# Will this change to a Trainium2 kernel pass its check?

The kernel runs 3 model parts in a row (bertb, ebf, cerebras) on the 8 cores of one Trainium2 chip. It is written with Tile and Bass and kept as a source tree under src/, which a build step joins into one file. The check builds it, runs it in the instruction-level simulator with the race detector on, and compares the outputs with a reference. The source before the change passes.

## The change

~~~diff
--- a/src/bertb/load.py
+++ b/src/bertb/load.py
@@ -10,7 +10,7 @@
     return Vectors(w, "bh", specs, w.nc.scalar)
 def turn_head_vectors(w, vec):
     vec.turn(w.arena.ring(7))
-    vec.scaled("b_q scaled", "b_q", 2, SCALE)
+    vec.scaled("b_q", 2, SCALE)
 def vectors(w):
     keys = ("b_o", "g_a", "b_a", "b_up", "b_down", "g_m", "b_m")
     return Vectors(w, "b", [(key, w.ins["bertb_" + key][:], 128) for key in keys], w.nc.scalar)
--- a/src/bertb/qkv.py
+++ b/src/bertb/qkv.py
@@ -1,5 +1,5 @@
 from src.bertb.config import BLOCKS, CHUNKS, DIM, HALF, HEADS, KEY_TILES, PART, SCALE, SEGMENTS, TOKENS
-from src.common.linear import chain
+from src.common.linear import act_out, chain
 from src.common.world import Act, Alu, F32, at
 PARTS = ((0, 128, (0, 1)), (128, 192, (2,)))
 class Heads:
@@ -23,7 +23,7 @@
             chain(nc, out[:hi - lo, :], [(w_k[:, k, lo:hi], self.x_t[:, k, a:b]) for k in range(BLOCKS)])
             for n, h in enumerate(heads):
                 rows = slice(DIM * n, DIM * n + DIM)
-                nc.scalar.activation(self.k[h][:DIM, a:b], out[rows, :], Act.Identity, bias=self.vec.col("b_k", part, DIM * n, DIM * n + DIM))
+                act_out(self.w, self.k[h][:DIM, a:b], out[rows, :], self.vec.col("b_k", part, DIM * n, DIM * n + DIM))
     def queries(self, part):
         lo, hi, heads = PARTS[part]
         w_q, nc = self.w.stream["b.wq"], self.w.nc
@@ -34,8 +34,8 @@
             chain(nc, out[:hi - lo, :], [(w_q[:, k, lo:hi], view(k)) for k in range(BLOCKS)])
             for n, h in enumerate(heads):
                 rows = slice(DIM * n, DIM * n + DIM)
-                nc.scalar.activation(self.q[h][:DIM, 80 * r:80 * r + 320], out[rows, :], Act.Identity,
-                                     bias=self.vec.col("b_q scaled", part, DIM * n, DIM * n + DIM), scale=SCALE)
+                bias = self.vec.col("scaled b_q", part, DIM * n, DIM * n + DIM)
+                act_out(self.w, self.q[h][:DIM, 80 * r:80 * r + 320], out[rows, :], bias, SCALE)
     def values(self, t):
         out = self.ring.tile([128, HEADS * DIM])
         chain(self.w.nc, out[:], [(self.x_t[:, k, 128 * t:128 * (t + 1)], self.w.stream["b.wv"][:, k, :]) for k in range(BLOCKS)])
--- a/src/cerebras/config.py
+++ b/src/cerebras/config.py
@@ -6,10 +6,10 @@
 HIDDEN_BLOCKS = HIDDEN // 8 // 128
 GROUP = 384
 QUERIES = 128
+SCALE = -0.088388348
 class Attention:
     name, heads, dim, keys = NAME, 3, 128, TOKENS
     tile, tiles = 128, 1
     turn = 2
     blocks = (0, 128), (128, 256), (256, 384)
-    scale = -0.088388348
 
--- a/src/cerebras/qkv.py
+++ b/src/cerebras/qkv.py
@@ -1,5 +1,5 @@
-from src.cerebras.config import BLOCKS, GROUP, QUERIES, TOKENS, Attention
-from src.common.linear import add_out, chain, copy_out
+from src.cerebras.config import BLOCKS, GROUP, QUERIES, TOKENS, SCALE
+from src.common.linear import act_out, add_out, chain, copy_out
 from src.common.world import at
 def qkv(w, h, vec):
     nc = w.nc
@@ -17,7 +17,7 @@
         view = lambda b: h[:, b, :].rearrange("p (r i) -> p r i", r=8)[:, :, at(half * 16, 16)]
         out = ring.tile([128, QUERIES])
         chain(nc, out[:], [(w_q[:, b, c], view(b)) for b in range(BLOCKS)])
-        add_out(w, queries[:, n, :], out[:], vec.col("b_q", n), Attention.scale)
+        act_out(w, queries[:, n, :], out[:], vec.col("scaled b_q", n), SCALE)
     for t in range(2):
         out = ring.tile([128, GROUP])
         chain(nc, out[:], [(h[:, b, 128 * t:128 * (t + 1)], w_v[:, b, :]) for b in range(BLOCKS)])
--- a/src/common/linear.py
+++ b/src/common/linear.py
@@ -22,10 +22,12 @@
         w.nc.vector.tensor_copy(out, in_)
     else:
         w.nc.scalar.activation(out, in_, Act.Identity)
-def add_out(w, out, in_, bias, scale=1.0):
+def add_out(w, out, in_, bias):
     w.turn += 1
-    if w.turn % 2 or scale != 1.0:
-        w.nc.vector.tensor_scalar(out, in_, bias, scale, Alu.add, Alu.mult)
+    if w.turn % 2:
+        w.nc.vector.tensor_scalar(out, in_, bias, None, Alu.add)
     else:
-        w.nc.scalar.activation(out, in_, Act.Identity, bias=bias)
+        act_out(w, out, in_, bias)
+def act_out(w, out, in_, bias, scale=1.0):
+    w.nc.scalar.activation(out, in_, Act.Identity, bias=bias, scale=scale)
 
--- a/src/common/order.py
+++ b/src/common/order.py
@@ -5,6 +5,14 @@
 def run(steps):
     for _ in steps:
         pass
+class Kept:
+    def __init__(self, steps):
+        self.steps = self._keep(steps)
+    def _keep(self, steps):
+        self.result = yield from steps
+    def finish(self):
+        run(self.steps)
+        return self.result
 def together(main, side, per=1):
     for _ in main:
         for _ in range(per):
--- a/src/common/vectors.py
+++ b/src/common/vectors.py
@@ -1,5 +1,5 @@
 from src.common.world import Alu, BF16, F32
-SPARE = 2
+SPARE = 3
 class Vectors:
     def __init__(self, w, name, specs, queue):
         self.w, self.name, self.first, self.stages = w, name, {}, []
@@ -23,10 +23,10 @@
             turned = ring.tile([128, used], BF16)
             self.w.nc.tensor.transpose(turned[:], stage[:used, :], self.w.identity[:used, :used])
             self.w.nc.vector.tensor_copy(self.columns[:, base:base + used], turned[:])
-    def scaled(self, key, source, n, factor):
-        a, b = self.first[source], self.free
+    def scaled(self, key, n, factor):
+        a, b = self.first[key], self.free
         self.w.nc.vector.tensor_scalar(self.columns[:, b:b + n], self.columns[:, a:a + n], factor, None, Alu.mult)
-        self.first[key], self.free = b, b + n
+        self.first["scaled " + key], self.free = b, b + n
     def col(self, key, k=0, low=0, high=128):
         c = self.first[key] + k
         return self.columns[low:high, c:c + 1]
--- a/src/ebf/config.py
+++ b/src/ebf/config.py
@@ -8,10 +8,10 @@
 PIECE = 17
 QUERIES = 8 * SEGMENTS * PIECE
 PAD = 1
+SCALE = -0.125
 class Attention:
     name, heads, dim, keys = NAME, 3, 64, TOKENS
     tile, tiles = 102, 4
     turn = 6
     blocks = (0, 128), (128, 192)
-    scale = -0.125
 
--- a/src/ebf/gate.py
+++ b/src/ebf/gate.py
@@ -1,4 +1,4 @@
-from src.common.linear import chain
+from src.common.linear import chain, project
 from src.common.norm import affine, normalize
 from src.common.world import Act, Alu
 from src.ebf.config import BLOCKS, GATE_BLOCKS, NEAR, REACH, SEGMENTS, SPAN, TAPS, WIDE
@@ -33,8 +33,8 @@
                 half = self.halves[m // WIDE][:, m % WIDE, :].rearrange("p (s i) -> p s i", s=SEGMENTS)
                 self.w.nc.scalar.activation(half, out[:, i, :, :], Act.Gelu_apprx_tanh, bias=self.vec.col("b_in", m))
         return self.halves
-def contract(w, halves, diag, mask, vec, pair, ring):
-    nc, w_out = w.nc, w.stream["e.wout"]
+def convolve(w, halves, diag, mask, vec, ring):
+    nc = w.nc
     keep, u = halves
     yield from normalize(w, "e2", ring, u[:], u[:])
     for b in range(WIDE):
@@ -43,29 +43,26 @@
             yield
     for c in (slice(0, REACH), slice(WIDTH - REACH, WIDTH)):
         nc.vector.tensor_tensor(u[:, :, c], u[:, :, c], mask[:, None, c].broadcast_to([128, WIDE, REACH]), Alu.mult)
+    yield
     prod = w.arena.tile("e.prod", [128, WIDE, SEGMENTS, NEAR])
-    yield
     for lo in range(0, WIDE, 4):
         out = ring.tile([128, 4, SEGMENTS, NEAR])
         for b in range(lo, lo + 4):
             spans = u[:, b, :].rearrange("p (s i) -> p s i", s=SEGMENTS)
             chain(nc, out[:, b - lo, :, :], [(diag[:, WIDE * j + b, :], spans[:, :, j:j + NEAR]) for j in range(TAPS)])
-            if b % 2:
-                yield
+            yield
         for b in range(lo, lo + 4):
             nc.vector.tensor_tensor(prod[:, b, :, :], out[:, b - lo, :, :], near(keep[:, b, :]), Alu.mult)
         yield
+    return prod
+def contract(w, prod, mask, vec, pair, ring):
+    w_out = w.stream["e.wout"]
     def done(blocks, out):
         for i, m in enumerate(blocks):
-            nc.vector.scalar_tensor_tensor(
+            w.nc.vector.scalar_tensor_tensor(
                 pair[:, BLOCKS + m, :, :], out[:, i, :].rearrange("p (s i) -> p s i", s=SEGMENTS),
                 vec.col("b_out", m), near(mask[:]), Alu.add, Alu.mult)
     flat = lambda b: prod[:, b, :, :].rearrange("p s i -> p (s i)")
     pairs = lambda m: [(w_out[:, k, 128 * m:128 * (m + 1)], flat(k)) for k in range(WIDE)]
-    for m in range(0, BLOCKS, 2):
-        out = ring.tile([128, 2, SEGMENTS * NEAR])
-        for i in range(2):
-            chain(nc, out[:, i, :], pairs(m + i))
-            yield
-        done((m, m + 1), out)
+    project(w, ring, BLOCKS, SEGMENTS * NEAR, pairs, done)
 
--- a/src/ebf/qkv.py
+++ b/src/ebf/qkv.py
@@ -1,7 +1,7 @@
 from concourse import bass
-from src.common.linear import add_out, chain, copy_out
+from src.common.linear import act_out, chain, copy_out
 from src.common.world import at
-from src.ebf.config import BLOCKS, PAD, PIECE, QUERIES, SEGMENTS, TOKENS, Attention
+from src.ebf.config import BLOCKS, PAD, PIECE, QUERIES, SEGMENTS, TOKENS, SCALE
 PARTS = ((0, 128, ""), (128, 192, " c"))
 def windows(base):
     return bass.AP(tensor=base.tensor, offset=base.offset, ap=[base.ap[0], [32, 8], [256, SEGMENTS], [1, PIECE]])
@@ -21,7 +21,7 @@
             out = ring.tile([128, 384])
             chain(nc, out[:m, :], [(w_k[:, k, lo:hi], ha[:, k, PAD + c:PAD + c + 384]) for k in range(BLOCKS)])
             for at64 in range(0, m, 64):
-                add_out(w, heads.k[2 * n + at64 // 64][:64, c:c + 384], out[at64:at64 + 64, :], vec.col("b_k" + part, 0, at64, at64 + 64))
+                act_out(w, heads.k[2 * n + at64 // 64][:64, c:c + 384], out[at64:at64 + 64, :], vec.col("b_k" + part, 0, at64, at64 + 64))
             yield
     h = w.half(nc.tensor)
     for n, (lo, hi, part) in enumerate(PARTS):
@@ -31,7 +31,7 @@
         pieces = lambda ap: ap.rearrange("p (n j) -> p n j", j=PIECE)
         for at64 in range(0, m, 64):
             to = pieces(heads.q[2 * n + at64 // 64][:64, :])[:, :, ::-1]
-            add_out(w, to, pieces(out[at64:at64 + 64, :]), vec.col("b_q" + part, 0, at64, at64 + 64), Attention.scale)
+            act_out(w, to, pieces(out[at64:at64 + 64, :]), vec.col("scaled b_q", n, at64, at64 + 64), SCALE)
         yield
     for t in range(TOKENS // 128):
         out = ring.tile([128, 192])
--- a/src/schedule.py
+++ b/src/schedule.py
@@ -15,10 +15,12 @@
 from src.cerebras import plan as c_plan
 from src.cerebras import proj as c_proj
 from src.cerebras import qkv as c_qkv
+from src.cerebras.config import SCALE as C_SCALE
 from src.common import consts
 from src.common import inboxes
 from src.common.arena import Arena
 from src.common.exchange import Meeting
+from src.common.order import Kept
 from src.common.order import run as run_rest
 from src.common.pipeline import Pipelines
 from src.common.stream import Stream
@@ -33,6 +35,7 @@
 from src.ebf import plan as e_plan
 from src.ebf import proj as e_proj
 from src.ebf import qkv as e_qkv
+from src.ebf.config import SCALE as E_SCALE
 from src.ebf.config import MERGE_TAPS, NEAR, SEGMENTS, TAPS, WIDE
 PE, ACT, DVE, POOL = (getattr(mybir.EngineType, name) for name in ("PE", "Activation", "DVE", "Pool"))
 def run(tc, ins, outs):
@@ -76,7 +79,9 @@
     w.meeting = Meeting(w, inboxes.FIRST)
     recv = b_attention.attention(w, heads, head_vec, maxima)
     e_vec.turn(w.arena.ring(2))
+    e_vec.scaled("b_q", 2, E_SCALE)
     c_vec.turn(w.arena.ring(2))
+    c_vec.scaled("b_q", 3, C_SCALE)
     w.warm(3.4, 3)
     x1 = b_tokens.first(w, recv, own, b_vec)
     w.stream.advance("b.proj")
@@ -102,17 +107,17 @@
     ha = e_hand_in.all_tokens(w, every, e_vec)
     w.stream.advance("e.qkv")
     pair = w.arena.tile("e.pair", [128, WIDE, SEGMENTS, NEAR])
-    filler = e_gate.contract(w, halves, diag.tile, mask, e_vec, pair, w.arena.ring(6, 7))
+    gate = Kept(e_gate.convolve(w, halves, diag.tile, mask, e_vec, w.arena.ring(6, 7)))
     for n, _ in enumerate(e_qkv.qkv(w, heads, ha, e_vec, w.arena.ring(0, 1, 2, 3, 4, 5))):
         if n >= 2:
-            next(filler)
+            next(gate.steps)
         next(making, None)
         next(making, None)
     w.stream.advance("e.att")
-    recv = e_attention.attention(w, heads, w.stream["e.bias"], e_vec, filler)
+    recv = e_attention.attention(w, heads, w.stream["e.bias"], e_vec, gate.steps)
     run_rest(diag3.make(w.nc.gpsimd, 8, WIDE))
-    run_rest(filler)
-    w.warm(3, 0)
+    e_gate.contract(w, gate.finish(), mask, e_vec, pair, w.arena.ring(6, 7))
+    w.warm(0.6, 0)
     xm = e_merge.residual(w, y, e_vec)
     e_proj.proj(w, recv, mask, e_vec, pair)
     w.stream.advance("e.gate")
~~~

## Review

The diff raises SPARE from 2 to 3 and calls scaled on e_vec and c_vec, each of which writes extra columns after the turned vectors. What do the lines of src/common/vectors.py show about how columns, free and SPARE are sized, and which key names the attribute first holds?

~~~text
$ cat -n src/common/vectors.py | sed -n '1,40p'
1	from src.common.world import Alu, BF16, F32
2	SPARE = 2
3	class Vectors:
4	    def __init__(self, w, name, specs, queue):
5	        self.w, self.name, self.first, self.stages = w, name, {}, []
6	        rows = 0
7	        for group in _groups(specs):
8	            used = sum(n for *_, n in group)
9	            stage = w.arena.tile(name + ".rows", [128, 128], copy=len(self.stages) % 2)
10	            if any(width < 128 for _, _, width, _ in group):
11	                w.nc.vector.memset(stage[:used, :], 0.0)
12	            at = 0
13	            for key, v, width, n in group:
14	                queue.dma_start(out=stage[at:at + n, :width], in_=v.rearrange("(n p) -> n p", p=width))
15	                self.first[key] = rows + at
16	                at += n
17	            self.stages.append((stage, rows, used))
18	            rows += used
19	        self.free = rows
20	        self.columns = w.arena.tile(name + ".vec", [128, rows + SPARE], F32)
21	    def turn(self, ring):
22	        for stage, base, used in self.stages:
23	            turned = ring.tile([128, used], BF16)
24	            self.w.nc.tensor.transpose(turned[:], stage[:used, :], self.w.identity[:used, :used])
25	            self.w.nc.vector.tensor_copy(self.columns[:, base:base + used], turned[:])
26	    def scaled(self, key, source, n, factor):
27	        a, b = self.first[source], self.free
28	        self.w.nc.vector.tensor_scalar(self.columns[:, b:b + n], self.columns[:, a:a + n], factor, None, Alu.mult)
29	        self.first[key], self.free = b, b + n
30	    def col(self, key, k=0, low=0, high=128):
31	        c = self.first[key] + k
32	        return self.columns[low:high, c:c + 1]
33	def _groups(specs):
34	    groups, used = [[]], 0
35	    for key, v, width in specs:
36	        n = v.shape[0] // width
37	        if used + n > 128:
38	            groups.append([])
39	            used = 0
40	        groups[-1].append((key, v, width, n))
~~~

Lines 19 to 29 show that columns holds rows + SPARE columns and scaled copies n adjacent columns from first[source], so e_vec.scaled("b_q", 2, ...) needs the two parts of b_q to be neighbours. Which lines of src/ name b_q, .scaled( or Vectors(, and in which order are the specs of ebf and cerebras listed?

~~~text
$ grep -rnE 'b_q|\.scaled\(|Vectors\(|Attention\.scale|\.scale\b|add_out|\.vec"|b_k' src
src/ebf/plan.py:18:    Item("e.vec", 1024, "b.in", "e.mlp"),
src/ebf/attention.py:2:from src.common.linear import add_out
src/ebf/attention.py:11:            add_out(w, mix_t[b][:, m * t:m * (t + 1)], turned[:n, b, :], vec.col("b_v" + " c" * b, 0, 0, n))
src/ebf/load.py:10:    for key in ("b_q", "b_k", "b_v"):
src/ebf/load.py:14:    return Vectors(w, "e", specs, w.nc.gpsimd)
src/ebf/qkv.py:2:from src.common.linear import add_out, chain, copy_out
src/ebf/qkv.py:24:                add_out(w, heads.k[2 * n + at64 // 64][:64, c:c + 384], out[at64:at64 + 64, :], vec.col("b_k" + part, 0, at64, at64 + 64))
src/ebf/qkv.py:34:            add_out(w, to, pieces(out[at64:at64 + 64, :]), vec.col("b_q" + part, 0, at64, at64 + 64), Attention.scale)
src/main.py:8:    for key in ("b_q", "b_k", "b_v"):
src/schedule.py:7:from src.bertb import qkv as b_qkv
src/schedule.py:60:    heads = b_qkv.Heads(w, head_vec)
src/schedule.py:68:    own = b_qkv.own_tokens(w, x_t, b_vec)
src/common/norm.py:46:    norm.scale(rstd, c if out is None else out, form)
src/common/vectors.py:20:        self.columns = w.arena.tile(name + ".vec", [128, rows + SPARE], F32)
src/common/linear.py:25:def add_out(w, out, in_, bias, scale=1.0):
src/cerebras/plan.py:15:    Item("c.vec", 512, "b.in", "c.down"),
src/cerebras/attention.py:3:from src.common.linear import add_out
src/cerebras/attention.py:9:            add_out(w, mix_t[:, b, :], turned[:, b, :], vec.col("b_v", b))
src/cerebras/load.py:9:    keys = ("b_q", "b_k", "b_v", "g_a", "b_a", "b_o", "g_m", "b_m", "b_up", "b_down")
src/cerebras/load.py:10:    return Vectors(w, "c", [(key, i(key)[:], 128) for key in keys], w.nc.gpsimd)
src/cerebras/qkv.py:2:from src.common.linear import add_out, chain, copy_out
src/cerebras/qkv.py:16:        add_out(w, keys[:, n, :], out[:], vec.col("b_k", n))
src/cerebras/qkv.py:20:        add_out(w, queries[:, n, :], out[:], vec.col("b_q", n), Attention.scale)
src/bertb/tokens.py:28:        norms[h].scale(rstd[:, PART * h:PART * (h + 1)], z[h][:])
src/bertb/plan.py:15:    Item("bh.vec", 64, "b.in", "b.att"),
src/bertb/plan.py:17:    Item("b.vec", 512, "b.in", "e.in"),
src/bertb/load.py:8:    for key in ("b_q", "b_k", "b_v"):
src/bertb/load.py:10:    return Vectors(w, "bh", specs, w.nc.scalar)
src/bertb/load.py:13:    vec.scaled("b_q scaled", "b_q", 2, SCALE)
src/bertb/load.py:16:    return Vectors(w, "b", [(key, w.ins["bertb_" + key][:], 128) for key in keys], w.nc.scalar)
src/bertb/qkv.py:26:                nc.scalar.activation(self.k[h][:DIM, a:b], out[rows, :], Act.Identity, bias=self.vec.col("b_k", part, DIM * n, DIM * n + DIM))
src/bertb/qkv.py:38:                                     bias=self.vec.col("b_q scaled", part, DIM * n, DIM * n + DIM), scale=SCALE)
~~~

The grep shows Items of 64 bytes for bh.vec, 1024 for e.vec and 512 for c.vec, and src/ebf/load.py line 10 as a loop over b_q, b_k and b_v. Which order and which widths do b_q and its second part have there, and how many columns result?

~~~text
$ cat -n src/ebf/load.py | sed -n '1,30p'
1	import numpy as np
2	from concourse import bass, mybir
3	from src.common.vectors import Vectors
4	from src.common.world import Alu, BF16, at
5	from src.ebf.config import PIECE, REACH, SEGMENTS, SPAN, TOKENS, WIDE
6	SIX = ("g_a", "b_a", "b_o", "g_g", "b_g", "b_out", "b_merge", "g_m", "b_m", "b_mdown")
7	def vectors(w):
8	    i = lambda key: w.ins["ebf_" + key]
9	    specs = []
10	    for key in ("b_q", "b_k", "b_v"):
11	        specs += [(key, i(key)[0:128], 128), (key + " c", i(key)[128:192], 64)]
12	    specs += [(key, i(key)[:], 128) for key in (*SIX, "b_in", "g_s", "b_s", "b_mup")]
13	    specs += [(key, i(key).rearrange("j n -> (j n)"), 128) for key in ("taps", "merge_taps")]
14	    return Vectors(w, "e", specs, w.nc.gpsimd)
15	def mask(w):
16	    table = np.ones((8, SEGMENTS, SPAN), mybir.dt.np(BF16))
17	    table[0, 0, :REACH] = 0
18	    table[7, SEGMENTS - 1, -REACH:] = 0
19	    source = w.nc.inline_tensor(table.reshape(8, SEGMENTS * SPAN), name="e_mask_table")
20	    out = w.arena.tile("e.mask", [128, SEGMENTS * SPAN])
21	    row = source[at(w.rank(w.nc.gpsimd), 1), :].flatten()
22	    w.nc.gpsimd.dma_start(out=out[:], in_=row.partition_broadcast(128))
23	    return out
24	SHIFTED = 1328
25	def shifted_bias(w):
26	    nc = w.nc
27	    n = 2 * TOKENS - 1
28	    padded = nc.dram_tensor("e_bias_rows", [3, n + 2], BF16)
29	    shifted = nc.dram_tensor("e_bias_shifted", [12, SHIFTED], BF16)
30	    rows = w.arena.tile("e.rawbias", [3, n + 2])
~~~

The grep of b_q and Vectors printed Item("c.vec", 512, ...) at line 15 of src/cerebras/plan.py and left the placing of c.vec unshown. Which Items stand next to c.vec, and over which stages do they live?

~~~text
$ cat -n src/cerebras/plan.py | sed -n '1,50p'
1	from src.cerebras.config import OUT_PARTS
2	from src.common.arena import Item
3	from src.common.norm import items as norm_items
4	from src.common.stream import Load
5	LOADS = [
6	    Load("c.wk", "cerebras_w_k", 1536, 384, "e.qkv", "c.qkv"),
7	    Load("c.wq", "cerebras_w_q", 1536, 384, "e.qkv", "c.qkv"),
8	    Load("c.wv", "cerebras_w_v", 1536, 384, "e.gate", "c.qkv"),
9	    Load("c.wo", "cerebras_w_o", 384, 1536, "e.gate", "c.proj"),
10	    Load("c.wup", "cerebras_w_up", 1536, 768, "c.qkv", "c.up"),
11	    Load("c.wdown", "cerebras_w_down", 768, 1536, "c.qkv", "c.down"),
12	]
13	ITEMS = [load.item() for load in LOADS] + [
14	    Item("c.rows", 256, "b.in", "b.proj", 2),
15	    Item("c.vec", 512, "b.in", "c.down"),
16	    Item("c.mask", 512, "b.in", "c.att"),
17	    Item("c.mine", 384, "c.in", "c.in"),
18	    Item("c.every", 3072, "e.merge", "c.in"),
19	    Item("c.h", 6144, "c.in", "c.qkv"),
20	    Item("c.xb", 1536, "c.in", "c.proj"),
21	    Item("c.q", 768, "c.qkv", "c.att"),
22	    Item("c.k", 1536, "c.qkv", "c.att"),
23	    Item("c.v", 1536, "c.qkv", "c.att"),
24	    Item("c.s", 1024, "c.att", "c.att", 2),
25	    Item("c.p", 512, "c.att", "c.att", 3),
26	    Item("c.pt", 512, "c.att", "c.att", 2),
27	    Item("c.stat", 16, "c.att", "c.att", 5),
28	    Item("c.mix", 768, "c.att", "c.att", 2),
29	    Item("c.mixT", 768, "c.att", "c.proj"),
30	    Item("c.part", 3072, "c.proj", "c.proj"),
31	    Item("c.recv", 3072, "e.merge", "c.proj"),
32	    Item("c.x1", 768, "c.proj", "c.down"),
33	    Item("c.x1b", 1536, "c.proj", "c.down"),
34	    Item("c.mine2", 768, "c.proj", "c.proj"),
35	    Item("c.every2", 6144, "e.merge", "c.up"),
36	    Item("c.hid", 3072, "c.up", "c.down"),
37	]
38	for norm in (
39	    ("c1", "c.in", "c.in", 6, 32),
40	    ("c2", "c.proj", "c.proj", 12, 32),
41	):
42	    ITEMS += norm_items(*norm)
43	for n, (lo, hi) in enumerate(OUT_PARTS):
44	    ITEMS += [Item(f"c.part2{n}", 512 * (hi - lo), "c.down", "c.down"), Item(f"c.recv2{n}", 512 * (hi - lo), "e.merge", "c.down")]
45	    ITEMS += [Item(f"c.y{n}", 64 * (hi - lo), "c.down", "c.down"), Item(f"c.all{n}", 512 * (hi - lo), "c.down", "c.down")]
~~~

Lines 10 to 11 of src/ebf/load.py place b_q and b_q c as neighbours, the second of width 64, so columns a and a+1 serve n of 0 and 1; cerebras/plan.py keeps c.vec from b.in to c.down with 512 bytes. cerebras/plan.py line 2 imports Item from src/common/arena.py: how does tile check the size of a tile against its Item, and what does ring give?

~~~text
$ cat -n src/common/arena.py | sed -n '20,99p'
20	        return index(self.first) <= index(other.last) and index(other.first) <= index(self.last)
21	def layout(items):
22	    life = lambda i: index(i.last) - index(i.first) + 1
23	    orders = [lambda i, p=p: (-i.bytes() * life(i) ** p, index(i.first)) for p in (0, 0.25, 0.5, 0.75, 1, 1.5, 2)]
24	    orders += [lambda i, n=n: (i.bytes() < n, -life(i), -i.bytes()) for n in (2048, 4096, 8192, 16384)]
25	    orders += [lambda i, n=n: (i.bytes() < n, index(i.first), -i.bytes()) for n in (2048, 4096, 8192, 16384)]
26	    plans = [_first_fit(sorted(items, key=key)) for key in orders]
27	    dice = Random(1)
28	    for _ in range(TRIES):
29	        if min(plan[0] for plan in plans) <= SBUF_BYTES:
30	            break
31	        p = dice.random()
32	        shaken = {item.name: item.bytes() * life(item) ** p * (1 + dice.random()) for item in items}
33	        plans.append(_first_fit(sorted(items, key=lambda i: -shaken[i.name])))
34	    top, offsets = min(plans, key=lambda plan: plan[0])
35	    assert top <= SBUF_BYTES, f"the plan needs {top} bytes"
36	    for item in items:
37	        item.offset = offsets[item.name]
38	    return {item.name: item for item in items}
39	def _first_fit(items):
40	    placed, offsets, top = [], {}, 0
41	    for item in items:
42	        at = 0
43	        for other in sorted((o for o in placed if o.meets(item)), key=lambda o: offsets[o.name]):
44	            if at + item.bytes() <= offsets[other.name]:
45	                break
46	            at = max(at, offsets[other.name] + other.bytes())
47	        offsets[item.name] = at
48	        top = max(top, at + item.bytes())
49	        placed.append(item)
50	    return top, offsets
51	class Arena:
52	    def __init__(self, world, stack, items):
53	        self.items = layout(items)
54	        assert len(self.items) == len(items)
55	        self.pool = stack.enter_context(world.tc.sbuf_pool(name="arena", bufs=1))
56	        self.banks = stack.enter_context(world.tc.psum_pool(name="banks", bufs=1))
57	        self.made = 0
58	    def tile(self, name, shape, dtype=BF16, copy=0):
59	        item = self.items[name]
60	        size = 4 if dtype == F32 else 2
61	        for n in shape[1:]:
62	            size *= n
63	        assert size <= item.size and copy < item.copies, (name, size, item.size)
64	        self.made += 1
65	        step = -(-item.size // ALIGN) * ALIGN
66	        return self.pool.tile(shape, dtype, offset=item.offset + copy * step, name=f"{name.replace('.', '_')}_{self.made}")
67	    def ring(self, *starts):
68	        return Ring(self, starts)
69	class Ring:
70	    def __init__(self, arena, starts):
71	        self.arena, self.starts, self.turn = arena, starts, 0
72	    def tile(self, shape, dtype=F32):
73	        start = self.starts[self.turn % len(self.starts)]
74	        self.turn += 1
75	        self.arena.made += 1
76	        return self.arena.banks.tile(shape, dtype, offset=start * BANK, name=f"bank{start}_{self.arena.made}")
~~~

Lines 58 to 66 of src/common/arena.py place a tile at its Item's fixed offset and assert its size, and the diff alters no Item, so only the column counts decide for vec. The diff defines SCALE in src/ebf/config.py and src/cerebras/config.py while bertb imports its own SCALE: how does src/build.py keep equal names of joined modules apart?

~~~text
$ cat -n src/build.py | sed -n '1,80p'
1	"""Joins the modules under src/ into the graded kernel file: python src/build.py [output file].
2	
3	The modules import each other as usual, by full path: "from src.common.arena import place", "from src.common import arena".
4	The walk starts at src/main.py. In the joined file each module's top-level names get the module's path as a prefix, so two
5	modules may use the same name. Not supported: "import *", imports of src modules inside a function, look-ups of a
6	module's names by string (globals(), getattr on a module), assignments to another module's names.
7	"""
8	import ast
9	import json
10	import sys
11	from pathlib import Path
12	
13	SRC = Path(__file__).resolve().parent
14	NAME = (SRC / "NAME").read_text().strip()
15	FUNCS = (ast.FunctionDef, ast.AsyncFunctionDef, ast.Lambda)
16	COMPS = (ast.ListComp, ast.SetComp, ast.DictComp, ast.GeneratorExp)
17	
18	
19	def path_of(module):
20	    return SRC.parent / (module.replace(".", "/") + ".py")
21	
22	
23	def bound(nodes):
24	    """Names that these statements bind in their own scope."""
25	    out, todo = set(), list(nodes)
26	    while todo:
27	        n = todo.pop()
28	        if isinstance(n, (ast.FunctionDef, ast.AsyncFunctionDef, ast.ClassDef)):
29	            out.add(n.name)
30	        elif isinstance(n, (ast.Import, ast.ImportFrom)):
31	            out |= {(a.asname or a.name).split(".")[0] for a in n.names}
32	        elif isinstance(n, COMPS):
33	            todo += [x for x in ast.walk(n) if isinstance(x, ast.NamedExpr)]
34	        elif not isinstance(n, ast.Lambda):
35	            if isinstance(n, ast.Name) and not isinstance(n.ctx, ast.Load):
36	                out.add(n.id)
37	            if isinstance(n, (ast.ExceptHandler, ast.MatchAs, ast.MatchStar)) and n.name:
38	                out.add(n.name)
39	            todo += ast.iter_child_nodes(n)
40	    return out
41	
42	
43	class Module:
44	    def __init__(self, name):
45	        self.name, self.text = name, path_of(name).read_text()
46	        self.tree = ast.parse(self.text, str(path_of(name)))
47	        self.prefix = "" if name == "src.main" else name.removeprefix("src.").replace(".", "_") + "__"
48	        self.names, self.modules, self.drop, self.edits, self.strong, self.futures = {}, {}, [], [], set(), []
49	        for n in ast.walk(self.tree):
50	            ours = isinstance(n, ast.ImportFrom) and (n.level or (n.module or "").split(".")[0] == "src")
51	            ours = ours or isinstance(n, ast.Import) and any(a.name.split(".")[0] == "src" for a in n.names)
52	            if ours and (n not in self.tree.body or getattr(n, "level", 0)):
53	                sys.exit(f"{path_of(name)}:{n.lineno}: import src modules at the top of the file, by full path")
54	            if ours:
55	                self.drop.append(n)
56	                for a in n.names:
57	                    if isinstance(n, ast.Import):
58	                        if not a.asname:
59	                            sys.exit(f"{path_of(name)}:{n.lineno}: write 'import {a.name} as x'")
60	                        self.modules[a.asname] = a.name
61	                    elif path_of(f"{n.module}.{a.name}").exists():
62	                        self.modules[a.asname or a.name] = f"{n.module}.{a.name}"
63	                    else:
64	                        self.names[a.asname or a.name] = (n.module, a.name, n.lineno)
65	            elif isinstance(n, ast.ImportFrom) and n.module == "__future__":
66	                self.drop.append(n)
67	        self.own = bound(n for n in self.tree.body if n not in self.drop)
68	        self.imports = list(dict.fromkeys([m for m, _, _ in self.names.values()] + list(self.modules.values())))
69	
70	    def resolve(self, name, at):
71	        if name in self.own:
72	            return self.name, self.prefix + name
73	        if name not in self.names:
74	            sys.exit(f"{at}: {self.name} has no name {name}")
75	        module, there, line = self.names[name]
76	        return load(module).resolve(there, f"{path_of(self.name)}:{line}")
77	
78	    def edit(self, line, col, old, new):
79	        if new != old:
80	            self.edits.append((line, col, old, new))
~~~

The hunk of src/schedule.py moves contract behind the attention and shortens the warm call, and the arena lines show that tiles share SBUF by stage. What does the part of src/schedule.py around these hunks place before and after?

~~~text
$ cat -n src/schedule.py | sed -n '58,132p'
58	    e_vec = e_load.vectors(w)
59	    c_vec = c_load.vectors(w)
60	    heads = b_qkv.Heads(w, head_vec)
61	    heads.x_t = x_t = b_load.turn(w, x)
62	    b_load.turn_head_vectors(w, head_vec)
63	    w.stream.advance("b.qkv")
64	    e_load.position_bias(w, shifted)
65	    heads.keys(0)
66	    heads.queries(0)
67	    b_vec.turn(w.arena.ring(0))
68	    own = b_qkv.own_tokens(w, x_t, b_vec)
69	    maxima = b_attention.Maxima(w, heads)
70	    for part in (heads.keys, heads.queries):
71	        part(1)
72	        maxima.step()
73	    for t in range(KEY_TILES):
74	        heads.values(t)
75	        maxima.step()
76	    w.meeting = Meeting(w, inboxes.FIRST)
77	    recv = b_attention.attention(w, heads, head_vec, maxima)
78	    e_vec.turn(w.arena.ring(2))
79	    c_vec.turn(w.arena.ring(2))
80	    w.warm(3.4, 3)
81	    x1 = b_tokens.first(w, recv, own, b_vec)
82	    w.stream.advance("b.proj")
83	    w.stream.advance("b.up")
84	    mine = e_hand_in.Mine(w)
85	    y = b_tokens.second(w, x1, b_vec, mine.half)
86	    edges, every = e_hand_in.start(w, mine.norm)
87	    span, diag = e_hand_in.Span(w, e_vec), e_load.Diagonals(w, e_vec, "e.diag", "taps", TAPS)
88	    diag3 = e_load.Diagonals(w, e_vec, "e.diag3", "merge_taps", MERGE_TAPS)
89	    span.own(mine.norm)
90	    heads = e_qkv.Heads(w)
91	    making = diag.make(w.nc.vector, 0, 4)
92	    run_rest(diag.make(w.nc.gpsimd, 4, WIDE))
93	    run_rest(diag3.make(w.nc.gpsimd, 0, 8))
94	    w.table(GELU)
95	    expand = e_gate.Expand(w, span.tile, e_vec)
96	    expand.own()
97	    for _ in range(12):
98	        next(making)
99	    span.neighbours(edges)
100	    halves = expand.rest()
101	    w.table(EXP)
102	    ha = e_hand_in.all_tokens(w, every, e_vec)
103	    w.stream.advance("e.qkv")
104	    pair = w.arena.tile("e.pair", [128, WIDE, SEGMENTS, NEAR])
105	    filler = e_gate.contract(w, halves, diag.tile, mask, e_vec, pair, w.arena.ring(6, 7))
106	    for n, _ in enumerate(e_qkv.qkv(w, heads, ha, e_vec, w.arena.ring(0, 1, 2, 3, 4, 5))):
107	        if n >= 2:
108	            next(filler)
109	        next(making, None)
110	        next(making, None)
111	    w.stream.advance("e.att")
112	    recv = e_attention.attention(w, heads, w.stream["e.bias"], e_vec, filler)
113	    run_rest(diag3.make(w.nc.gpsimd, 8, WIDE))
114	    run_rest(filler)
115	    w.warm(3, 0)
116	    xm = e_merge.residual(w, y, e_vec)
117	    e_proj.proj(w, recv, mask, e_vec, pair)
118	    w.stream.advance("e.gate")
119	    w.stream.advance("e.merge")
120	    w.meeting = Meeting(w, inboxes.SECOND)
121	    x2 = e_merge.merge(w, pair, diag3.tile, xm)
122	    y1 = e_mlp.mlp(w, x2, e_vec)
123	    w.table(EXP)
124	    x = y1[:, :, 0:32]
125	    every = c_hand_in.start(w, x)
126	    sent = b_out.send(w, y), e_out.send(w, y1)
127	    h, xb = c_hand_in.finish(w, x, every, c_vec)
128	    w.stream.advance("c.qkv")
129	    q, k, v = c_qkv.qkv(w, h, c_vec)
130	    mix_t = c_attention.attention(w, q, k, v, causal, c_vec)
131	    b_out.store(w, sent[0])
132	    e_out.store(w, sent[1])
~~~

The diff replaces the inline loop of contract with project from src/common/linear.py and adds act_out there. What do the lines of src/common/linear.py show about what project calls, whether it is a generator, and how done receives its blocks?

~~~text
$ cat -n src/common/linear.py | sed -n '1,40p'
1	from src.common.world import Act, Alu
2	def chain(nc, out, pairs):
3	    last = len(pairs) - 1
4	    for i, (lhs, rhs) in enumerate(pairs):
5	        nc.tensor.matmul(out, lhs, rhs, start=i == 0, stop=i == last)
6	def project(w, ring, blocks, width, pairs, done):
7	    for _ in projecting(w, ring, blocks, width, pairs, done):
8	        pass
9	def projecting(w, ring, blocks, width, pairs, done, per=0):
10	    per = per or 512 // width
11	    for first in range(0, blocks, per):
12	        group = range(first, min(first + per, blocks))
13	        out = ring.tile([128, len(group), width])
14	        for i, m in enumerate(group):
15	            chain(w.nc, out[:, i, :], pairs(m))
16	            if m == group[-1]:
17	                done(group, out)
18	            yield
19	def copy_out(w, out, in_):
20	    w.turn += 1
21	    if w.turn % 2:
22	        w.nc.vector.tensor_copy(out, in_)
23	    else:
24	        w.nc.scalar.activation(out, in_, Act.Identity)
25	def add_out(w, out, in_, bias, scale=1.0):
26	    w.turn += 1
27	    if w.turn % 2 or scale != 1.0:
28	        w.nc.vector.tensor_scalar(out, in_, bias, scale, Alu.add, Alu.mult)
29	    else:
30	        w.nc.scalar.activation(out, in_, Act.Identity, bias=bias)
~~~

src/build.py line 4 prefixes names per module, so three SCALE do not clash; schedule.py lines 111 to 118 drain filler before e.gate, and linear.py line 10 gives project 512 // width per bank. Left open are the 256 float columns of e.vec, the filler count, warm(0.6, 0) and the lives of e.prod and e.wout: which lines of src/ set these names?

~~~text
$ grep -rnE '^(TAPS|MERGE_TAPS|REACH|NEAR|SPAN|WIDE|BLOCKS|GATE_BLOCKS|SEGMENTS|DIM|HIDDEN|HIDDEN_BLOCKS|ALIGN|WIDTH|PIECE|PAD|KEEP)[ ,].*=|filler|"e\.(prod|wout|mask|pair|u|keep|diag)"|"c\.rows"|def warm|Attention$|e_mlp|b_mup' src
src/ebf/config.py:3:BLOCKS, WIDE, GATE_BLOCKS = 6, 12, 24
src/ebf/config.py:4:SEGMENTS, OWN = 3, 96
src/ebf/config.py:5:REACH, SPAN = 4, 40
src/ebf/config.py:6:NEAR = 34
src/ebf/config.py:7:TAPS, MERGE_TAPS = 7, 3
src/ebf/config.py:8:PIECE = 17
src/ebf/config.py:10:PAD = 1
src/ebf/mlp.py:15:        return nc.scalar.activation(hid[:, m, :], out, Act.Silu, bias=vec.col("b_mup", m))
src/ebf/gate.py:5:WIDTH = SEGMENTS * SPAN
src/ebf/gate.py:37:    nc, w_out = w.nc, w.stream["e.wout"]
src/ebf/gate.py:46:    prod = w.arena.tile("e.prod", [128, WIDE, SEGMENTS, NEAR])
src/ebf/plan.py:11:    Load("e.wout", "ebf_w_out", 1536, 768, "b.up", "e.gate"),
src/ebf/plan.py:20:    Item("e.mask", 240, "b.in", "e.proj"),
src/ebf/plan.py:21:    Item("e.diag", 21504, "e.in", "e.gate"),
src/ebf/plan.py:44:    Item("e.prod", 2448, "e.qkv", "e.gate"),
src/ebf/plan.py:45:    Item("e.pair", 2448, "e.qkv", "e.merge"),
src/ebf/attention.py:4:def attention(w, heads, bias, vec, filler):
src/ebf/attention.py:18:        done, filler,
src/ebf/load.py:12:    specs += [(key, i(key)[:], 128) for key in (*SIX, "b_in", "g_s", "b_s", "b_mup")]
src/ebf/load.py:20:    out = w.arena.tile("e.mask", [128, SEGMENTS * SPAN])
src/ebf/qkv.py:4:from src.ebf.config import BLOCKS, PAD, PIECE, QUERIES, SEGMENTS, TOKENS, Attention
src/schedule.py:31:from src.ebf import mlp as e_mlp
src/schedule.py:87:    span, diag = e_hand_in.Span(w, e_vec), e_load.Diagonals(w, e_vec, "e.diag", "taps", TAPS)
src/schedule.py:104:    pair = w.arena.tile("e.pair", [128, WIDE, SEGMENTS, NEAR])
src/schedule.py:105:    filler = e_gate.contract(w, halves, diag.tile, mask, e_vec, pair, w.arena.ring(6, 7))
src/schedule.py:108:            next(filler)
src/schedule.py:112:    recv = e_attention.attention(w, heads, w.stream["e.bias"], e_vec, filler)
src/schedule.py:114:    run_rest(filler)
src/schedule.py:122:    y1 = e_mlp.mlp(w, x2, e_vec)
src/common/world.py:19:    def warm(self, us, bank):
src/common/arena.py:8:ALIGN = 64
src/common/attend.py:48:def attend(w, cfg, rings, q, k, v, bias, done, filler=iter(())):
src/common/attend.py:62:        next(filler, None)
src/cerebras/config.py:3:BLOCKS, OWN = 12, 32
src/cerebras/config.py:6:HIDDEN_BLOCKS = HIDDEN // 8 // 128
src/cerebras/plan.py:14:    Item("c.rows", 256, "b.in", "b.proj", 2),
src/cerebras/qkv.py:1:from src.cerebras.config import BLOCKS, GROUP, QUERIES, TOKENS, Attention
src/bertb/config.py:2:BLOCKS, HIDDEN_BLOCKS = WIDTH // 128, HIDDEN // 128
src/bertb/config.py:3:SEGMENTS, OWN = 5, 160
~~~

Width is SEGMENTS * NEAR = 3 * 34 = 102, so project takes 512 // 102 = 5 blocks in one tile of 5 * 102 * 4 = 2040 bytes; e.prod, e.wout and e.diag are planned to e.gate, and attend.py line 62 gives next a default. Line 19 of src/common/world.py defines warm: what does warm(0.6, 0) issue, and can its count become zero?

~~~text
$ cat -n src/common/world.py | sed -n '1,60p'
1	from concourse import bass, mybir
2	BF16, F32 = mybir.dt.bfloat16, mybir.dt.float32
3	Act, Alu, Axis = mybir.ActivationFunctionType, mybir.AluOpType, mybir.AxisListType
4	CORES = 8
5	EXP, GELU, SILU = "natural_log_exp_and_others", "gelu_apprx_tanh_and_others", "silu_and_others"
6	ALL = [list(range(CORES))]
7	class World:
8	    def __init__(self, tc, ins, outs):
9	        self.tc, self.nc, self.ins, self.outs = tc, tc.nc, ins, outs
10	        self.turn = 0
11	        self._pid = {}
12	    def read_rank(self):
13	        for engine in (self.nc.tensor, self.nc.vector, self.nc.gpsimd):
14	            self._pid[engine.engine] = engine.partition_id()
15	    def rank(self, engine):
16	        return self._pid[engine.engine]
17	    def table(self, name):
18	        self.nc.scalar.preload_act_table_set(name)
19	    def warm(self, us, bank):
20	        out = self.arena.ring(bank).tile([128, 512])
21	        for _ in range(int(us / 0.27)):
22	            self.nc.tensor.matmul(out[:], self.zeros[:, :128], self.zeros[:], start=True, stop=True)
23	    def half(self, engine):
24	        return self.rank(engine) % 2
25	def at(offset, size):
26	    return bass.ds(offset, size)
~~~

int(0.6 / 0.27) is 2, so warm still writes its bank 0 tile with two matmuls. The width of b_mup is still unread, and src/ebf/plan.py holds the Item of e.vec. Which weight widths and lives of the gate tiles stand there?

~~~text
$ cat -n src/ebf/plan.py | sed -n '1,60p'
1	from src.common.arena import Item
2	from src.common.norm import items as norm_items
3	from src.common.stream import Load
4	LOADS = [
5	    Load("e.wk", "ebf_w_k", 768, 192, "b.proj", "e.qkv"),
6	    Load("e.wq", "ebf_w_q", 768, 192, "b.proj", "e.qkv"),
7	    Load("e.wv", "ebf_w_v", 768, 192, "b.proj", "e.qkv"),
8	    Load("e.win", "ebf_w_in", 768, 3072, "b.proj", "e.in"),
9	    Load("e.woab", "ebf_w_o", 768, 768, "b.up", "e.proj", rows=128, group=192),
10	    Load("e.woc", "ebf_w_o", 768, 768, "b.up", "e.proj", rows=64, group=192, low=128, padded=True),
11	    Load("e.wout", "ebf_w_out", 1536, 768, "b.up", "e.gate"),
12	    Load("e.wmerge", "ebf_w_merge", 1536, 768, "b.down", "e.merge"),
13	    Load("e.wmup", "ebf_w_mup", 768, 1536, "e.qkv", "e.mlp"),
14	    Load("e.wmdown", "ebf_w_mdown", 1536, 768, "e.qkv", "e.mlp"),
15	]
16	ITEMS = [load.item() for load in LOADS] + [
17	    Item("e.rows", 256, "b.in", "b.proj", 2),
18	    Item("e.vec", 1024, "b.in", "e.mlp"),
19	    Item("e.rawbias", 3074, "b.in", "b.in"),
20	    Item("e.mask", 240, "b.in", "e.proj"),
21	    Item("e.diag", 21504, "e.in", "e.gate"),
22	    Item("e.diag3", 9216, "e.in", "e.merge"),
23	    Item("e.bias", 18432, "b.qkv", "e.att"),
24	    Item("e.mine", 1152, "b.down", "e.in"),
25	    Item("e.c", 576, "b.down", "e.in", 2),
26	    Item("e.edge", 288, "e.in", "e.in"),
27	    Item("e.edges", 2304, "b.att", "e.in"),
28	    Item("e.every", 9216, "b.att", "e.in"),
29	    Item("e.ha", 9240, "e.in", "e.qkv"),
30	    Item("e.halo", 288, "e.in", "e.in"),
31	    Item("e.hg", 1440, "e.in", "e.in"),
32	    Item("e.q", 816, "b.down", "e.att", 3),
33	    Item("e.k", 1536, "b.down", "e.att", 3),
34	    Item("e.v", 2304, "b.down", "e.att"),
35	    Item("e.s", 3072, "e.att", "e.att", 2),
36	    Item("e.p", 1536, "e.att", "e.att", 3),
37	    Item("e.pt", 1224, "e.att", "e.att", 2),
38	    Item("e.stat", 16, "e.att", "e.att", 5),
39	    Item("e.mix", 384, "e.att", "e.att", 2),
40	    Item("e.mixT", 816, "e.att", "e.proj", 2),
41	    Item("e.recvab", 816, "b.att", "e.proj"),
42	    Item("e.recvc", 816, "b.att", "e.proj"),
43	    Item("e.both", 2880, "e.in", "e.gate", 2),
44	    Item("e.prod", 2448, "e.qkv", "e.gate"),
45	    Item("e.pair", 2448, "e.qkv", "e.merge"),
46	    Item("e.merged", 2304, "e.merge", "e.merge"),
47	    Item("e.xm", 2304, "e.gate", "e.merge"),
48	    Item("e.x2", 1152, "e.merge", "e.mlp"),
49	    Item("e.h2", 1152, "e.mlp", "e.mlp"),
50	    Item("e.hid", 2304, "e.mlp", "e.mlp"),
51	    Item("e.y", 1152, "e.mlp", "c.proj"),
52	    Item("e.all", 12288, "c.in", "c.proj"),
53	]
54	for norm in (
55	    ("e10", "b.down", "e.in", 6, 48),
56	    ("e11", "b.down", "e.in", 6, 48),
57	    ("e2", "e.qkv", "e.gate", 12, 120),
58	    ("e3", "e.mlp", "e.mlp", 6, 96),
59	):
60	    ITEMS += norm_items(*norm)
~~~

w_mup is 1536 wide, so b_mup likely takes 12 columns and e.vec has room; e.both and e.wout live to e.gate, the norm e2 to e.gate, e.mask to e.proj. The queries of ebf now leave through act_out into a view ending in ::-1, formerly on nc.vector: which lines of the libraries limit negative steps on an access pattern or on activation?

~~~text
$ grep -rnE '[Nn]egative (step|stride)|step (<|>|>=|<=) 0|def activation\(|stride.*(<|>=) 0|reversed (view|step|access)|bias.*(start_partition|base_partition|partition_size)' lib/concourse
(library or docs, not printed)
~~~

The pattern printed a single unrelated hit and the stub line 489 of bass_core_rust.pyi for activation, so no limit on negative steps for the activation engine was shown; that point stays open and weighs lightly. What does the check of the changed kernel give when every hazard is weighed on the lines read?

## Verdict

1. The change moves the query bias outputs of ebf and cerebras to nc.scalar, with bias columns scaled ahead, and gives nc.scalar all the ebf key outputs, which add_out shared between nc.vector and nc.scalar; it splits contract into convolve and contract.
2. Values: the old (x + b) * s of linear.py:28 equals s * x + s * b. src/ebf/load.py:11 puts b_q c next to b_q, and vectors.py:11 zeroes its unused width, so "scaled b_q" with n picks the right column.
3. Memory: no Item changes, so the layout holds. arena.py:63 asserts sizes. e.vec has 256 float columns; with 12 for b_mup about 246 + 3 are likely used. c.vec has 128 and likely uses 87 + 3. The bias widths were inferred, not read.
4. Lives: e.prod, e.both and e.wout reach e.gate, e.mask reaches e.proj (ebf/plan.py). contract runs where run_rest(filler) stood, before advance("e.gate").
5. PSUM: 512 // 102 = 5 blocks need 2040 bytes in project's tile. warm(0.6, 0) issues 2 matmuls.
6. Generators: attend.py:62 has a default for next; Kept.finish drains the rest and returns prod. Exhaustion during the qkv loop is unlikely.
7. Names: build.py prefixes each module's names, so SCALE does not clash.
8. Open and heaviest: activation writing a view with step -1; the grep of lib/concourse showed no limit. It likely passes.

Forecast: passes.

## The check

~~~text
tile_stack_bertb_ebf_cerebras.py: 46 modules, 1621 lines
Relative error of output 0 in the simulator: 5.341e-03
Relative error of output 1 in the simulator: 7.260e-03
Relative error of output 2 in the simulator: 7.900e-03
1 passed
~~~

## What the pass rests on

The changed kernel passed with errors of at most 7.900e-03; the negative step on nc.scalar thus ran. The new scaled columns of c.vec are computed from columns that turn writes on nc.vector, so the order of these two statements in src/schedule.py is a candidate. What do the libraries say about a read of a tile that nothing has yet written?

~~~text
$ grep -rnE 'uninitialized|never written|before (it is |being )?written|read before|no writer|without (a )?(prior )?write|not been written|unwritten' lib/concourse
(library or docs, not printed)
~~~

The hunk of src/schedule.py prints e_vec.scaled and c_vec.scaled straight after their turn calls, and the safety of the new columns hangs on that sequence. At which lines does the changed file hold these four statements, so that one can be moved alone?

~~~text
$ cat -n src/schedule.py | sed -n '74,92p'
74	        part(1)
75	        maxima.step()
76	    for t in range(KEY_TILES):
77	        heads.values(t)
78	        maxima.step()
79	    w.meeting = Meeting(w, inboxes.FIRST)
80	    recv = b_attention.attention(w, heads, head_vec, maxima)
81	    e_vec.turn(w.arena.ring(2))
82	    e_vec.scaled("b_q", 2, E_SCALE)
83	    c_vec.turn(w.arena.ring(2))
84	    c_vec.scaled("b_q", 3, C_SCALE)
85	    w.warm(3.4, 3)
86	    x1 = b_tokens.first(w, recv, own, b_vec)
87	    w.stream.advance("b.proj")
88	    w.stream.advance("b.up")
89	    mine = e_hand_in.Mine(w)
90	    y = b_tokens.second(w, x1, b_vec, mine.half)
91	    edges, every = e_hand_in.start(w, mine.norm)
92	    span, diag = e_hand_in.Span(w, e_vec), e_load.Diagonals(w, e_vec, "e.diag", "taps", TAPS)
~~~

bass_interp_rust.pyi lines 453 to 465 and 1131 show that the simulator checks by default for reads of unwritten bytes or bytes of another tensor; schedule.py lines 83 and 84 hold c_vec.turn and then c_vec.scaled. If only these two lines change places, does the check find the read of the b_q columns of c.vec before nc.vector has copied them?

The safety rests on the order of turn before scaled. Line 25 of src/common/vectors.py lets nc.vector write the turned b_q columns into columns, and scaled reads them on nc.vector to make the new bias. Written in this order, the read depends on that copy. With lines 83 and 84 of src/schedule.py exchanged, the program gives that read no earlier writer, so the simulator should meet unwritten bytes of c.vec in the read.

~~~diff
--- a/src/schedule.py
+++ b/src/schedule.py
@@ -80,8 +80,8 @@
     recv = b_attention.attention(w, heads, head_vec, maxima)
     e_vec.turn(w.arena.ring(2))
     e_vec.scaled("b_q", 2, E_SCALE)
+    c_vec.scaled("b_q", 3, C_SCALE)
     c_vec.turn(w.arena.ring(2))
-    c_vec.scaled("b_q", 3, C_SCALE)
     w.warm(3.4, 3)
     x1 = b_tokens.first(w, recv, own, b_vec)
     w.stream.advance("b.proj")
~~~

The build likely succeeds, and the simulator should stop with an uninitialized read of the c.vec tile by the tensor_scalar on the vector engine: a bad read, not a race, deadlock or wrong values.

~~~text
tile_stack_bertb_ebf_cerebras.py: 46 modules, 1621 lines
E   concourse.bass_interp.WorkerFailure: Worker process crashed during simulation: 1 (exit code 1), 2 (exit code 1), 3 (exit code 1), 4 (exit code 1), 5 (exit code 1), 6 (exit code 1), 7 (exit code 1), 8 (exit code 1)
E   Worker 1 raised RuntimeError: Attempt to read data for sbuf tensor c_vec_21_239 (id: 25) accessed memory that's uninitialized [len(self.mem_ids) = 270]
E   caused by RuntimeError: in instruction I-1132: OpDebugInfo(OpDebugInfoData { op_name: None, tensorizer_id: None, filename: Some("tile_stack_bertb_ebf_cerebras.py"), lineno: Some(457), bass_funcname: Some("common_vectors__Vectors.scaled"), kernel_name: Some("test_tile_stack_bertb_ebf_cerebras:timed_kernel"), 
E   (The other workers' errors are in this exception's `raised`, and on stderr.)
1 failed
~~~

## Why

In the changed src/schedule.py, c_vec.turn stands before c_vec.scaled. In src/common/vectors.py, turn copies the transposed rows into columns on nc.vector (line 25), and scaled then reads the b_q columns on nc.vector and writes the product into the spare columns, from which act_out in src/cerebras/qkv.py takes its bias. That order passed. With the two statements exchanged, worker 1 stopped in Vectors.scaled on an uninitialized read of c_vec_21_239. The runs do not isolate the same order for e_vec, the third spare column, the move of the query outputs to nc.scalar, or the split of contract into convolve and contract. The pattern to carry away: scaled held where turn on the same Vectors stood before it, as in turn_head_vectors of src/bertb/load.py, and failed for c_vec where it stood ahead of turn.

Read before the verdict: src/common/vectors.py:1-40, src/ebf/load.py:1-30, src/cerebras/plan.py:1-50, src/common/arena.py:20-99, src/build.py:1-80, src/schedule.py:58-132, src/common/linear.py:1-40, src/common/world.py:1-60, src/ebf/plan.py:1-60.
